# Will this change to a Trainium2 kernel pass its check?

The kernel runs 3 model parts in a row (ditxl, bertb, codegen350) on the 8 cores of one Trainium2 chip. It is written with Tile and Bass and kept as a source tree under src/, which a build step joins into one file. The check builds it, runs it in the instruction-level simulator with the race detector on, and compares the outputs with a reference. The source before the change passes.

## The change

~~~diff
--- a/src/bertb/layer.py
+++ b/src/bertb/layer.py
@@ -4,7 +4,7 @@
 from src.bertb import attn, loads, mlp, proj, qkv
 from src.codegen350 import loads as codegen, prep
 AF = mybir.ActivationFunctionType
-SENDS = 14
+SENDS = 13
 PE = "S0 S1 S2 S3 T0 S4 T1 S5 T2 X0 T3 T4 T5 X1"
 DVE = "S0 S1 S2 T0 S3 T1 S4 T2 S5 T3 X0 T4 T5 X1"
 def run(c):
@@ -17,11 +17,13 @@
     qkv.residual(c)
     proj.pool(c)
     mlp.dit_send(c)
-    mlp.pool(c)
+    mlp.rstd_pool(c, 0)
+    c.pool.wait_ge(c.s.tx, SENDS * c.pool.remote_dma_broadcast_local_sem_inc)
+    prep.clear(c)
+    mlp.rstd_pool(c, 1)
+    mlp.x_send(c)
     prep.turn(c, c.pool, 0, c.s.ct_pool)
     prep.twice(c)
-    c.pool.wait_ge(c.s.tx, SENDS * c.pool.remote_dma_broadcast_local_sem_inc)
-    prep.clear(c)
     qkv.pe(c)
     warm(c, 8, c.a["bw_qkv"][:, 0, 0, 0:512])
     steps(c, PE, {"S": attn.scores_pe, "T": attn.turn_pe, "X": attn.mix_pe})
--- a/src/bertb/mlp.py
+++ b/src/bertb/mlp.py
@@ -60,14 +60,12 @@
     norms.shift_scale(c.nc, a["bxn"][:], a["by"][:], a["bmv"][:, 0:1], a["brstd"][:]).then_inc(s.bd_dve, 1)
     v.wait_ge(s.bd_pe, 2)
     v.tensor_copy(a["bxT3"][:], a.bank16(0)[:, 0 : KT * MY_T]).then_inc(s.bd_dve, 1)
-def pool(c):
-    a, s, g = c.a, c.s, c.pool
-    g.wait_ge(s.bd_dve, 1)
-    norms.rstd(c, a["brstd"][:], a["bmv"][:, 1:2], EPS).then_inc(s.b_pool, 1)
-    g.wait_ge(s.bd_dve, 3)
-    norms.rstd(c, a["brstd"][:], a["bmv"][:, 1:2], EPS).then_inc(s.b_pool, 1)
-    g.wait_ge(s.bd_dve, 5)
-    exchange.gather(c, a["bxT3_all"][:], a["bxT3"][:], s.rx_x3)
+def rstd_pool(c, n):
+    c.pool.wait_ge(c.s.bd_dve, 2 * n + 1)
+    norms.rstd(c, c.a["brstd"][:], c.a["bmv"][:, 1:2], EPS).then_inc(c.s.b_pool, 1)
+def x_send(c):
+    c.pool.wait_ge(c.s.bd_dve, 5)
+    exchange.gather(c, c.a["bxT3_all"][:], c.a["bxT3"][:], c.s.rx_x3)
 def dit_send(c):
     for i in parts("down"):
         c.pool.wait_ge(*landed(c, i))
--- a/src/codegen350/loads.py
+++ b/src/codegen350/loads.py
@@ -1,5 +1,5 @@
 from src.bertb.mlp import y_all
-from src.common.exchange import PER_SHARED
+from src.common.exchange import PER_SEND, PER_SHARED
 from src.common.stream import issue, issue_parts, names
 from src.bertb.loads import AT as EARLY, LOADS as BEFORE
 from src.codegen350.config import B, I, J, PARTS
@@ -29,6 +29,7 @@
     cache(c, "k", a["ck"], x["codegen350_k_past"])
     issue(c, AT["bd"], a["cbd"][:], x["codegen350_b_down"][:].partition_broadcast(B))
 def late(c):
+    c.sp.wait_ge(c.s.rx_x3, PER_SEND)
     issue_parts(c, AT, "down", 2, c.a["cw_down"][:], c.x["codegen350_w_down"][:, :].rearrange("(k p) c -> p k c", p=128))
     for i in (0, 1):
         src = c.x["codegen350_w_o"][:, :].rearrange("(h e) c -> e h c", h=2)
~~~

## Review

The diff moves the wait on tx and prep.clear ahead of the second rstd, and makes c.sp wait on rx_x3 before loading cw_down. Starting from the hunk in mlp.py: what do the functions around pool read, write and signal, and on which semaphores?

~~~text
$ cat -n src/bertb/mlp.py | sed -n '1,80p'
1	from concourse import mybir
2	from src.common import exchange, norms
3	from src.common.arena import BF
4	from src.common.blocks import by_tiles, transposes
5	from src.common.stream import landed
6	from src.bertb import proj
7	from src.bertb.config import D, EPS, HM, KT, MY_T, T
8	from src.bertb.loads import AT, parts
9	from src.ditxl import mlp as ditxl
10	from src.ditxl.loads import AT as DIT
11	ALU, AF = mybir.AluOpType, mybir.ActivationFunctionType
12	WIDE = 8 * MY_T
13	OUT = ((6, slice(0, MY_T)), (7, slice(64, 64 + MY_T)))
14	def hidden(m):
15	    return slice(512 * (m // 4) + m % 4, 512 * (m // 4) + 512, 4)
16	def up_pe(c):
17	    for i in parts("up"):
18	        c.pe.wait_ge(*landed(c, i))
19	    c.pe.wait_ge(c.s.bp_dve, 5)
20	    for i in range(3):
21	        outs = [c.a.bank(3 + i)[:, MY_T * m : MY_T * m + MY_T] for m in range(8)]
22	        w = lambda m, k: c.a["bw_up"][:, k, hidden(8 * i + m)]
23	        by_tiles(c.nc, outs, w, lambda m, k: c.a["bx1T"][:, MY_T * k : MY_T * k + MY_T], KT).then_inc(c.s.bu_pe, 1)
24	def up_dve(c):
25	    c.dve.wait_ge(*landed(c, DIT["bup"]))
26	    for i in range(3):
27	        c.dve.wait_ge(c.s.bu_pe, i + 1)
28	        bias = c.a["bup_cols"][:, 8 * i : 8 * i + 8].unsqueeze(2).to_broadcast([128, 8, MY_T])
29	        ps = c.a.bank(3 + i)[:, 0:WIDE]
30	        c.dve.tensor_tensor(ps.rearrange("p (m t) -> p m t", m=8), ps.rearrange("p (m t) -> p m t", m=8), bias, ALU.add).then_inc(c.s.bu_dve, 1)
31	def up_act(c):
32	    for i in range(3):
33	        c.act.wait_ge(c.s.bu_dve, i + 1)
34	        c.act.activation(c.a["bhidT"][:, WIDE * i : WIDE * i + WIDE], c.a.bank(3 + i)[:, 0:WIDE], AF.Gelu_apprx_tanh).then_inc(c.s.bu_act, 1)
35	def down_pe(c):
36	    for i in parts("down"):
37	        c.pe.wait_ge(*landed(c, i))
38	    c.pe.wait_ge(c.s.bu_act, 3)
39	    lhsTs = [c.a["bhidT"][:, MY_T * m : MY_T * m + MY_T] for m in range(HM)]
40	    proj.two_chunks(c, lhsTs, [c.a["bw_down"][:, m, :] for m in range(HM)], OUT).then_inc(c.s.bd_pe, 1)
41	def columns_pe(c):
42	    c.pe.wait_ge(c.s.bd_dve, 4)
43	    ins = [c.a["bxn"][:, 128 * k : 128 * k + 128] for k in range(KT)]
44	    transposes(c.nc, c.a.bank16(0)[:, 0 : KT * MY_T], ins, c.a["id_b"]).then_inc(c.s.bd_pe, 1)
45	def dve(c):
46	    a, s, v = c.a, c.s, c.dve
47	    v.wait_ge(s.bd_pe, 1)
48	    v.wait_ge(s.b_pool, 4)
49	    proj.add_rows(c, OUT, s.bd_dve, 1)
50	    for n in ("bgm", "bbm"):
51	        v.wait_ge(*landed(c, AT[n]))
52	    v.drain()
53	    v.scalar_tensor_tensor(a["bt"][:], a["bx1"][:], a["bmv"][:, 0:1], a["bgm"][:], op0=ALU.subtract, op1=ALU.mult)
54	    v.wait_ge(s.b_pool, 5)
55	    v.drain()
56	    v.scalar_tensor_tensor(a["by"][:], a["bt"][:], a["brstd"][:], a["bbm"][:], op0=ALU.mult, op1=ALU.add).then_inc(s.bd_dve, 1)
57	    v.drain()
58	    norms.stats(c.nc, a["by"][:], 256, a["bst"][:], a["bmv"][:], again=(0,)).then_inc(s.bd_dve, 1)
59	    v.wait_ge(s.b_pool, 6)
60	    norms.shift_scale(c.nc, a["bxn"][:], a["by"][:], a["bmv"][:, 0:1], a["brstd"][:]).then_inc(s.bd_dve, 1)
61	    v.wait_ge(s.bd_pe, 2)
62	    v.tensor_copy(a["bxT3"][:], a.bank16(0)[:, 0 : KT * MY_T]).then_inc(s.bd_dve, 1)
63	def pool(c):
64	    a, s, g = c.a, c.s, c.pool
65	    g.wait_ge(s.bd_dve, 1)
66	    norms.rstd(c, a["brstd"][:], a["bmv"][:, 1:2], EPS).then_inc(s.b_pool, 1)
67	    g.wait_ge(s.bd_dve, 3)
68	    norms.rstd(c, a["brstd"][:], a["bmv"][:, 1:2], EPS).then_inc(s.b_pool, 1)
69	    g.wait_ge(s.bd_dve, 5)
70	    exchange.gather(c, a["bxT3_all"][:], a["bxT3"][:], s.rx_x3)
71	def dit_send(c):
72	    for i in parts("down"):
73	        c.pool.wait_ge(*landed(c, i))
74	    ditxl.y_send(c)
75	def y_send(c):
76	    c.pool.wait_ge(c.s.rx_x3, exchange.PER_SEND)
77	    exchange.gather_rows(c, y_all(c)[:, :], c.a["by"][:], c.s.rx_y1)
78	def y_all(c):
79	    return c.a.dram("by_dram", (T, D), BF)
~~~

mlp.py shows pool waiting bd_dve 1, 3 and 5, with by and bxT3 filled by dve at lines 56 and 62, and y_send waiting rx_x3. From the layer.py hunk: what is the whole order of pool and SP work, and where do late and prep.clear stand?

~~~text
$ cat -n src/bertb/layer.py | sed -n '1,70p'
1	from concourse import mybir
2	from src.common.blocks import preload, warm
3	from src.common.order import steps
4	from src.bertb import attn, loads, mlp, proj, qkv
5	from src.codegen350 import loads as codegen, prep
6	AF = mybir.ActivationFunctionType
7	SENDS = 14
8	PE = "S0 S1 S2 S3 T0 S4 T1 S5 T2 X0 T3 T4 T5 X1"
9	DVE = "S0 S1 S2 T0 S3 T1 S4 T2 S5 T3 X0 T4 T5 X1"
10	def run(c):
11	    loads.vectors(c)
12	    qkv.values_sp(c)
13	    loads.late(c)
14	    codegen.run(c)
15	    codegen.late(c)
16	    qkv.pool(c)
17	    qkv.residual(c)
18	    proj.pool(c)
19	    mlp.dit_send(c)
20	    mlp.pool(c)
21	    prep.turn(c, c.pool, 0, c.s.ct_pool)
22	    prep.twice(c)
23	    c.pool.wait_ge(c.s.tx, SENDS * c.pool.remote_dma_broadcast_local_sem_inc)
24	    prep.clear(c)
25	    qkv.pe(c)
26	    warm(c, 8, c.a["bw_qkv"][:, 0, 0, 0:512])
27	    steps(c, PE, {"S": attn.scores_pe, "T": attn.turn_pe, "X": attn.mix_pe})
28	    proj.pe(c)
29	    mlp.up_pe(c)
30	    mlp.down_pe(c)
31	    mlp.columns_pe(c)
32	    prep.keys_pe(c, range(prep.FILLS))
33	    preload(c, AF.Exp)
34	    for m in range(6):
35	        attn.exp_act(c, m)
36	    preload(c, AF.Gelu_apprx_tanh)
37	    mlp.up_act(c)
38	    prep.keys_out(c, (0, 1, 2, 3, 4, 5, 6, 8, 10))
39	    qkv.dve(c)
40	    steps(c, DVE, {"S": attn.max_dve, "T": attn.turn_dve, "X": attn.mix_dve})
41	    proj.dve(c)
42	    mlp.up_dve(c)
43	    prep.turn(c, c.dve, 1, c.s.ct_dve)
44	    mlp.dve(c)
45	    prep.keys_out(c, prep.ON_DVE)
~~~

layer.py shows late on SP right after codegen.run, and the tx wait and prep.clear formerly after prep.turn and prep.twice on pool. From the names tx, rx_x3, clear, turn and cw_down: where are they raised, waited for and placed?

~~~text
$ grep -rnE 's\.tx\b|rx_x3|def clear|sem_clear|def turn|def twice|cw_down|cw_o\b|SENDS|PER_SEND|bxT3_all' src
src/ditxl/proj.py:14:def turned(c, bank, ks):
src/ditxl/proj.py:19:    c.pe.wait_ge(s.rx_mix, 2 * exchange.PER_SEND)
src/ditxl/layer.py:9:SENDS = 10
src/ditxl/layer.py:38:    c.pool.wait_ge(c.s.tx, SENDS * c.pool.remote_dma_broadcast_local_sem_inc)
src/ditxl/mlp.py:26:        c.pe.wait_ge(rx, exchange.PER_SEND)
src/ditxl/mlp.py:88:    c.pe.wait_ge((c.s.rx_rs0, c.s.rx_rs1, c.s.rx_rs2)[i], exchange.PER_SEND)
src/ditxl/attn.py:28:def turn_pe(c, n):
src/ditxl/attn.py:34:def turn_dve(c, n):
src/ditxl/mod.py:58:    v.wait_ge(rx, exchange.PER_SEND)
src/schedule.py:7:from src.common.exchange import PER_SEND, PER_SHARED
src/schedule.py:17:    with section(c, "bertb", late=[(c.s.rx_y, PER_SHARED, "dy_dram"), (c.s.rx_x3, PER_SEND, "bxT3_all")]):
src/common/exchange.py:1:PER_SEND = 16
src/common/exchange.py:4:    return c.pool.remote_dma_broadcast_einops(out, src, rx, c.s.tx, **how)
src/bertb/layer.py:7:SENDS = 14
src/bertb/layer.py:23:    c.pool.wait_ge(c.s.tx, SENDS * c.pool.remote_dma_broadcast_local_sem_inc)
src/bertb/mlp.py:70:    exchange.gather(c, a["bxT3_all"][:], a["bxT3"][:], s.rx_x3)
src/bertb/mlp.py:76:    c.pool.wait_ge(c.s.rx_x3, exchange.PER_SEND)
src/bertb/attn.py:10:        c.pe.wait_ge(c.s.rx_k, exchange.PER_SEND)
src/bertb/attn.py:24:def turn_pe(c, m):
src/bertb/attn.py:30:def turn_dve(c, m):
src/bertb/plan.py:8:    "r4": [[("bxT3_all", (128, 8, KT * MY_T), BF)]],
src/bertb/loads.py:1:from src.common.exchange import PER_SEND
src/bertb/loads.py:16:    c.sp.wait_ge(c.s.rx_h2c, PER_SEND)
src/bertb/qkv.py:25:    def turned(which, bank):
src/bertb/qkv.py:72:    c.sp.wait_ge(c.s.rx_k, exchange.PER_SEND)
src/codegen350/layer.py:6:SENDS = 17
src/codegen350/layer.py:13:    c.pool.wait_ge(c.s.tx, SENDS * c.pool.remote_dma_broadcast_local_sem_inc)
src/codegen350/mlp.py:37:            c.pe.matmul(c.a.bank(PARTS[n])[0:B, :], c.a["chidT"][:, m, :], c.a["cw_down"][:, m, at(n)], start=m == 0, stop=False)
src/codegen350/mlp.py:44:            last = c.pe.matmul(c.a.bank(PARTS[n])[0:B, :], c.a["cmixT"][:, h, :], c.a["cw_o"][:, h, at(n)], start=False, stop=h == 1)
src/codegen350/mlp.py:47:    c.pe.wait_ge(c.s.rx_part, exchange.PER_SEND)
src/codegen350/mlp.py:64:    v.wait_ge(s.rx_sum, exchange.PER_SEND)
src/codegen350/mlp.py:74:    c.pool.wait_ge(c.s.rx_sum, exchange.PER_SEND)
src/codegen350/attn.py:10:def turned(c):
src/codegen350/plan.py:8:    "r5": [[("cw_up", (128, KT, 512), BF), ("cw_down", (128, HM, D), BF), ("cw_o", (128, 2, D), BF)]],
src/codegen350/loads.py:32:    issue_parts(c, AT, "down", 2, c.a["cw_down"][:], c.x["codegen350_w_down"][:, :].rearrange("(k p) c -> p k c", p=128))
src/codegen350/loads.py:35:        issue(c, AT[f"o{i}"], c.a["cw_o"][64 * i : 64 * i + 64, :, :], src)
src/codegen350/qkv.py:2:from src.common.exchange import PER_SEND
src/codegen350/qkv.py:13:    engine.wait_ge(c.s.rx_x3, PER_SEND)
src/codegen350/qkv.py:17:        out, src = c.a["chT"][:, k, :].rearrange("p (r t) -> p r t", r=2), c.a["bxT3_all"][:, 6:8, at : at + HALF]
src/codegen350/prep.py:10:def turn(c, engine, which, sem):
(42 lines in all)
~~~

The grep placed cw_down in region r5 of codegen350/plan.py line 8, and rx_x3 is now awaited by SP before it loads. Hazards: cw_down bytes under live bertb tiles, clear ordering, tx count. From plan.py line 8: which tiles lie at r5 and around it?

~~~text
$ cat -n src/codegen350/plan.py | sed -n '1,60p'
1	from src.codegen350.config import B, D, GROUPS, HM, I, J, KT, TURNED
2	from src.common.arena import BF, F32
3	PLAN = {
4	    "r1": [[("ckT", (128, TURNED, 128), BF), ("crot", (128, 4, 32, 16), F32), ("cwq2", (128, 2, KT, 128), BF)]],
5	    "r2": [[("ck", (128, I, 2, 256), BF)]],
6	    "r3": [[("cw", (128, 3, KT, 128), BF), ("ccos", (128, 16), BF), ("csin", (128, 16), BF)]],
7	    "r4": [[("bxT3_stays", (128, 2304), BF), ("crows", (B, 768), BF), ("cbd", (B, D), BF)]],
8	    "r5": [[("cw_up", (128, KT, 512), BF), ("cw_down", (128, HM, D), BF), ("cw_o", (128, 2, D), BF)]],
9	    "r6": [[("cv", (128, I, 2, 256), BF)]],
10	    "act": [[
11	        ("dy_on_its_way", (128, 1152), BF),
12	        ("chT", (128, KT, B), BF), 
13	        ("cqb", (128, 2, J, I, 2), BF), ("cprod", (128, J, 2, I), F32), ("cs", (128, GROUPS, 4), F32),
14	        ("cnmax", (GROUPS, J), F32), ("cnew", (GROUPS, J), F32), ("csum", (GROUPS, J), F32), ("crinv", (GROUPS, J), F32),
15	        ("cp", (GROUPS, 4, J, 32), BF), ("cpb", (128, 2, 2, J, GROUPS), BF), ("cnew_rows", (GROUPS, J, I), F32),
16	        ("cnew_v", (128, B), F32), ("cvn", (128, B), F32), ("cmixT", (128, 2, B), BF), ("chidT", (128, HM, B), BF), ("cpart", (B, 8, 128), BF),
17	        ("crecv", (B, 8, 128), BF), ("cslice", (B, 128), F32), ("call", (B, 8, 128), F32), 
18	        ("cx", (B, D), F32), ("cy", (B, D), BF),
19	    ]],
20	}
~~~

The same grep showed bxT3_all in region r4 of bertb/plan.py line 8. From that line: which bertb tiles share region r5 and its neighbours with cw_down?

~~~text
$ cat -n src/bertb/plan.py | sed -n '1,60p'
1	from src.common.arena import BF, F32
2	from src.bertb.config import D, E, HEADS, HM, KT, MY_T
3	VECTORS = ("bbv", "bbo", "bga", "bba", "bbd", "bgm", "bbm")
4	PLAN = {
5	    "r1": [[("bw_up", (128, KT, HM * 128), BF)]],
6	    "r2": [[("bw_qkv", (128, 3, KT, D), BF)]],
7	    "r3": [[("bw_o", (128, KT, D), BF)]],
8	    "r4": [[("bxT3_all", (128, 8, KT * MY_T), BF)]],
9	    "r6": [[("bw_down", (128, HM, D), BF)]],
10	    "kt": [[
11	        ("bkT_all", (128, 8, KT * MY_T), BF), ("bv_all", (128, 3, HEADS, E + 1), BF),
12	        ("bp", (128, 6, 384), BF), ("bpT", (128, 6, 384), BF), ("bmix", (MY_T, D), BF),
13	    ]],
14	    "act": [[
15	        ("dy_stays", (128, 1152), BF),
16	        ("bxT", (128, KT * MY_T), BF), ("bqT", (128, KT, 64), BF), ("bkT", (128, KT * MY_T), BF), ("bv", (MY_T, HEADS, E + 1), BF),
17	        ("bnmax", (128, 6), F32), ("brinv", (MY_T, HEADS), F32), ("bmixT", (128, KT * MY_T), BF),
18	        ("bx1", (MY_T, D), F32), ("bt", (MY_T, D), F32), ("bxn", (MY_T, D), BF), ("bx1T", (128, KT * MY_T), BF), ("bhidT", (128, HM * MY_T), BF),
19	        ("bst", (MY_T, 24), F32), ("bmv", (MY_T, 2), F32), ("brstd", (MY_T, 1), F32),
20	        *((n, (MY_T, D), BF) for n in VECTORS),
21	        ("by", (MY_T, D), BF), ("bxT3", (128, KT * MY_T), BF),
22	    ]],
23	}
~~~

layer.py line 24 calls prep.clear, whose definition the earlier listing, cut at 40 of 42 lines, did not show. From the names clear and b_pool: who defines the clear, and who else raises the same semaphores?

~~~text
$ grep -rnE 'clear|twice|b_pool|bd_dve|ct_pool|ct_dve' src
src/common/order.py:9:    c.a.used.clear()
src/bertb/proj.py:48:    v.wait_ge(s.b_pool, 2)
src/bertb/proj.py:50:    v.wait_ge(s.b_pool, 3)
src/bertb/proj.py:61:    norms.rstd(c, a["brstd"][:], a["bmv"][:, 1:2], EPS).then_inc(s.b_pool, 1)
src/bertb/proj.py:68:    last.then_inc(s.b_pool, 1)
src/bertb/layer.py:21:    prep.turn(c, c.pool, 0, c.s.ct_pool)
src/bertb/layer.py:22:    prep.twice(c)
src/bertb/layer.py:24:    prep.clear(c)
src/bertb/layer.py:43:    prep.turn(c, c.dve, 1, c.s.ct_dve)
src/bertb/mlp.py:42:    c.pe.wait_ge(c.s.bd_dve, 4)
src/bertb/mlp.py:48:    v.wait_ge(s.b_pool, 4)
src/bertb/mlp.py:49:    proj.add_rows(c, OUT, s.bd_dve, 1)
src/bertb/mlp.py:54:    v.wait_ge(s.b_pool, 5)
src/bertb/mlp.py:56:    v.scalar_tensor_tensor(a["by"][:], a["bt"][:], a["brstd"][:], a["bbm"][:], op0=ALU.mult, op1=ALU.add).then_inc(s.bd_dve, 1)
src/bertb/mlp.py:58:    norms.stats(c.nc, a["by"][:], 256, a["bst"][:], a["bmv"][:], again=(0,)).then_inc(s.bd_dve, 1)
src/bertb/mlp.py:59:    v.wait_ge(s.b_pool, 6)
src/bertb/mlp.py:60:    norms.shift_scale(c.nc, a["bxn"][:], a["by"][:], a["bmv"][:, 0:1], a["brstd"][:]).then_inc(s.bd_dve, 1)
src/bertb/mlp.py:62:    v.tensor_copy(a["bxT3"][:], a.bank16(0)[:, 0 : KT * MY_T]).then_inc(s.bd_dve, 1)
src/bertb/mlp.py:65:    g.wait_ge(s.bd_dve, 1)
src/bertb/mlp.py:66:    norms.rstd(c, a["brstd"][:], a["bmv"][:, 1:2], EPS).then_inc(s.b_pool, 1)
src/bertb/mlp.py:67:    g.wait_ge(s.bd_dve, 3)
src/bertb/mlp.py:68:    norms.rstd(c, a["brstd"][:], a["bmv"][:, 1:2], EPS).then_inc(s.b_pool, 1)
src/bertb/mlp.py:69:    g.wait_ge(s.bd_dve, 5)
src/bertb/qkv.py:54:    v.wait_ge(s.b_pool, 1)
src/bertb/qkv.py:59:    g.memset(a["bv"][:, :, E : E + 1], 1.0).then_inc(s.b_pool, 1)
src/bertb/qkv.py:63:    g.wait_ge(s.b_pool, 1)
src/bertb/qkv.py:70:    g.tensor_tensor(a["bx1"][:], a["dy"][0:MY_T, 0:D], a["bbo"][:], ALU.add).then_inc(s.b_pool, 1)
src/codegen350/qkv.py:26:    pe.wait_ge(c.s.ct_pool, 2)
src/codegen350/qkv.py:27:    pe.wait_ge(c.s.ct_dve, 1)
src/codegen350/qkv.py:44:    v.wait_ge(c.s.ct_pool, 3)
src/codegen350/prep.py:24:def twice(c):
src/codegen350/prep.py:29:    last.then_inc(c.s.ct_pool, 1)
src/codegen350/prep.py:30:def clear(c):
src/codegen350/prep.py:33:    last.then_inc(c.s.ct_pool, 1)
~~~

The grep put ct_pool rises in prep.py lines 29 and 33, with waits of 2 and 3 in codegen350/qkv.py. The clear now comes before turn and twice, so a ct_pool wait may be met by another rise. From those lines: what do turn, twice and clear touch and signal?

~~~text
$ cat -n src/codegen350/prep.py | sed -n '1,60p'
1	from concourse import mybir
2	from src.common.blocks import transposes
3	from src.common.stream import landed
4	from src.codegen350.config import J, TURNED
5	from src.codegen350.loads import AT
6	ALU = mybir.AluOpType
7	FILLS = TURNED // 8
8	BANKS = (1, 2, 3, 4)
9	ON_DVE = (7, 9, 11)
10	def turn(c, engine, which, sem):
11	    a = c.a
12	    for n in ("cos", "sin", "wk" if which else "wq"):
13	        engine.wait_ge(*landed(c, AT[n]))
14	    engine.wait_ge(c.s.bu_pe, 3)
15	    w = a["cw"][:, which].rearrange("p k (h e) -> p (k h) e", h=2)[:, :, 0:32].rearrange("p n (i two) -> p n i two", two=2)
16	    even, odd = w[:, :, :, 0], w[:, :, :, 1]
17	    cos, sin = (a[t][:].unsqueeze(1).to_broadcast([128, 16, 16]) for t in ("ccos", "csin"))
18	    t = a["crot"][:, :, 16 * which : 16 * which + 16]
19	    for i, (x, y) in enumerate(((even, cos), (odd, sin), (odd, cos), (even, sin))):
20	        engine.tensor_tensor(t[:, i], x, y, ALU.mult)
21	    engine.drain()
22	    engine.tensor_tensor(even, t[:, 0], t[:, 1], ALU.subtract)
23	    engine.tensor_tensor(odd, t[:, 2], t[:, 3], ALU.add).then_inc(sem, 1)
24	def twice(c):
25	    c.pool.drain()
26	    for h in (0, 1):
27	        for s in (0, 1):
28	            last = c.pool.tensor_copy(c.a["cwq2"][:, h, :, 64 * s : 64 * s + 64], c.a["cw"][:, 0, :, 64 * h : 64 * h + 64])
29	    last.then_inc(c.s.ct_pool, 1)
30	def clear(c):
31	    for t in ("cqb", "cpb", "cprod"):
32	        last = c.pool.memset(c.a[t][:], 0.0)
33	    last.then_inc(c.s.ct_pool, 1)
34	def done_with(c, n):
35	    return (c.s.ck_dve, ON_DVE.index(n) + 1) if n in ON_DVE else (c.s.ck_act, n + 1 - sum(m < n for m in ON_DVE))
36	def two(n):
37	    return 2 * n, 2 * n + 1
38	def keys_pe(c, fills):
39	    for n in fills:
40	        if n == 0:
41	            c.pe.wait_ge(c.s.bu_act, 3)
42	        if n % 3 == 0:
43	            for j in range(J):
44	                c.pe.wait_ge(*landed(c, AT[f"k{n // 3}{j}"]))
45	        if n >= 4:
46	            c.pe.wait_ge(*done_with(c, n - 4))
47	        ins = [c.a["ck"][:, i, h, 128 * pair : 128 * pair + 128] for i in two(n) for h in (0, 1) for pair in (0, 1)]
48	        transposes(c.nc, c.a.bank16(BANKS[n % 4]), ins, c.a["id_b"]).then_inc(c.s.ck_pe, 1)
49	def keys_out(c, fills):
50	    for n in fills:
51	        on_dve = n in ON_DVE
52	        (c.dve if on_dve else c.act).wait_ge(c.s.ck_pe, n + 1)
53	        out = c.a["ckT"][:, 8 * n : 8 * n + 8, :].rearrange("p u s -> p (u s)")
54	        (c.dve.tensor_copy if on_dve else c.act.copy)(out, c.a.bank16(BANKS[n % 4])).then_inc(c.s.ck_dve if on_dve else c.s.ck_act, 1)
~~~

prep.py: turn, twice and clear each raise ct_pool by 1 (lines 21 to 33), and clear memsets cqb, cpb and cprod; in the new order clear gives 1, turn 2, twice 3. From the waits that grep showed at codegen350/qkv.py 26, 27 and 44: which tiles follow the wait of 2, and does another wait cover twice's cwq2?

~~~text
$ cat -n src/codegen350/qkv.py | sed -n '1,60p'
1	from concourse import mybir
2	from src.common.exchange import PER_SEND
3	from src.common.stream import landed
4	from src.codegen350.config import B, COL_B, COL_G, HALF, J, KT, SCALE, XT
5	from src.codegen350.loads import AT
6	ALU, AF = mybir.AluOpType, mybir.ActivationFunctionType
7	def heads(ps):
8	    return ps[:, 0 : 2 * B].rearrange("p (h b) -> p h b", h=2)
9	def by_block(ap):
10	    return ap.rearrange("p (j i) -> p j i", j=J)
11	def rows(c, ks, on_act):
12	    engine = c.act if on_act else c.dve
13	    engine.wait_ge(c.s.rx_x3, PER_SEND)
14	    for k in ks:
15	        at = HALF * (k % XT)
16	        g, b = (c.a["cols"][:, col + k : col + k + 1] for col in (COL_G, COL_B))
17	        out, src = c.a["chT"][:, k, :].rearrange("p (r t) -> p r t", r=2), c.a["bxT3_all"][:, 6:8, at : at + HALF]
18	        if on_act:
19	            last = c.act.activation(out, src, AF.Identity, bias=b, scale=g)
20	        else:
21	            last = c.dve.tensor_scalar(out, src, g, b, op0=ALU.mult, op1=ALU.add)
22	    last.then_inc(c.s.cj_act if on_act else c.s.cj_dve, 1)
23	def pe(c):
24	    a, pe = c.a, c.pe
25	    pe.wait_ge(*landed(c, AT["wv"]))
26	    pe.wait_ge(c.s.ct_pool, 2)
27	    pe.wait_ge(c.s.ct_dve, 1)
28	    pe.wait_ge(c.s.cj_dve, 1)
29	    pe.wait_ge(c.s.cj_act, 1)
30	    q, kn, vn = heads(a.bank(0)), a.bank(5)[:, 0:B], a.bank(6)[:, 0:B]
31	    for k in range(KT):
32	        for out, w, opens in (
33	            (q[:, 0, :], a["cwq2"][:, 0, k, :], True),
34	            (kn, a["cw"][:, 1, k, :], True),
35	            (q[:, 1, :], a["cwq2"][:, 1, k, :], False),
36	            (vn, a["cw"][:, 2, k, :], True),
37	        ):
38	            last = pe.matmul(out, w, a["chT"][:, k, :], start=opens and k == 0, stop=k == KT - 1, skip_group_check=True)
39	    last.then_inc(c.s.cj_pe, 1)
40	def dve(c):
41	    a, v = c.a, c.dve
42	    q, kn = heads(a.bank(0)), a.bank(5)[:, 0:B]
43	    v.wait_ge(c.s.cj_pe, 1)
44	    v.wait_ge(c.s.ct_pool, 3)
45	    for s in (0, 1):
46	        at = slice(64 * s, 64 * s + 64)
47	        last = v.tensor_scalar(a["cqb"][at, :, :, :, s], q[at].rearrange("p h (j i) -> p h j i", j=J), SCALE, None, op0=ALU.mult)
48	    last.then_inc(c.s.cj_dve, 1)
49	    v.drain()
50	    for s in (0, 1):
51	        at = slice(64 * s, 64 * s + 64)
52	        last = v.tensor_tensor(a["cprod"][at, :, s, :], by_block(kn[at]), a["cqb"][at, s, :, :, s], ALU.mult)
53	    last.then_inc(c.s.cj_dve, 1)
54	def act(c):
55	    c.act.wait_ge(c.s.cj_pe, 1)
56	    c.act.copy(c.a["cvn"][:], c.a.bank(6)[:, 0:B]).then_inc(c.s.cj_act, 1)
~~~

codegen350/qkv.py line 26 waits ct_pool 2, then lines 32 to 38 read cwq2; clear plus turn now give 2 before twice writes cwq2. Lines 13 and 27 to 29 name no wait on twice. From the plans' import of src.common.arena: how are tiles laid out in region act, where cqb, cpb and cprod may share bytes with bertb tiles?

~~~text
$ cat -n src/common/arena.py | sed -n '1,60p'
1	from concourse import mybir
2	BF, F32 = mybir.dt.bfloat16, mybir.dt.float32
3	SIZE = {BF: 2, F32: 4}
4	BANK = 512
5	FIRST = 16512
6	SIZES = {"const": 8192, "r1": 36864, "r2": 27648, "r3": 9216, "r4": 20736, "r5": 21888, "r6": 36864, "act": 30720, "kt": 20480}
7	REGIONS, _at = {}, FIRST
8	for _name, _bytes in SIZES.items():
9	    REGIONS[_name] = (_at, _bytes)
10	    _at += _bytes
11	class Arena:
12	    def __init__(self, nc, plans):
13	        self.nc, self.where, self.made, self.used = nc, {}, {}, {}
14	        for plan in plans:
15	            for region, tenants in plan.items():
16	                base, size = REGIONS[region]
17	                for tenant in tenants:
18	                    at = 0
19	                    for name, shape, dtype in tenant:
20	                        assert name not in self.where, name
21	                        self.where[name] = (base + at, shape, dtype)
22	                        n = SIZE[dtype]
23	                        for d in shape[1:]:
24	                            n *= d
25	                        at += -(-n // 32) * 32
26	                    assert at <= size, (region, [t[0] for t in tenant], at, size)
27	        slab = nc.alloc_sbuf_tensor("arena", [128, sum(SIZES.values()) // 2], BF)
28	        assert nc.sbuf_base <= FIRST + sum(SIZES.values()) + 32, (nc.sbuf_base, slab)
29	        self.psum = nc.alloc_psum_tensor("psum", [128, 8 * BANK], F32)
30	    def __getitem__(self, name):
31	        if name not in self.made:
32	            offset, shape, dtype = self.where[name]
33	            self.made[name] = self.nc.alloc_sbuf_tensor_at(name, list(shape), dtype, offset=offset)
34	        self.used[name] = self.made[name]
35	        return self.made[name]
36	    def dram(self, name, shape, dtype):
37	        if name not in self.made:
38	            self.made[name] = self.nc.dram_tensor(name, list(shape), dtype, addr_space="Shared")
39	        self.used[name] = self.made[name]
40	        return self.made[name]
41	    def bank(self, i, n=1):
42	        return self.psum[:, i * BANK : (i + n) * BANK]
43	    def bank16(self, i, n=1):
44	        return self.bank(i, n).bitcast(BF)
~~~

arena.py lines 17 to 25 start each tenant at the region base and step by sizes rounded up to 32 bytes, so act tiles of both sections overlay. From the config modules that both plans import: what values of D, KT, MY_T, E, HEADS, HM, B, I, J and GROUPS give the offsets of cqb, cprod and cpb against bertb tiles?

~~~text
$ grep -rnE '^\(?[A-Z_0-9, ]+\)? = [^{]*$' src
src/ditxl/gates.py:2:GATES = ((18, "dgate2"), (45, "dgate5"))
src/ditxl/proj.py:7:ALU, AF = mybir.AluOpType, mybir.ActivationFunctionType
src/ditxl/proj.py:8:HALVES = (range(0, 5), range(5, KT))
src/ditxl/proj.py:9:PIECES = (6, 7, 4)
src/ditxl/config.py:1:T, D, HEADS, E = 768, 1152, 16, 72
src/ditxl/config.py:2:SCALE = 0.11785113
src/ditxl/config.py:3:EPS = 1e-6
src/ditxl/config.py:4:KT = D // 128
src/ditxl/config.py:5:MY_HEADS = 2
src/ditxl/config.py:6:MY_E = MY_HEADS * E
src/ditxl/config.py:7:MY_T = T // 8
src/ditxl/config.py:8:HALF = T // 2
src/ditxl/config.py:9:HID = 4608 // 8
src/ditxl/config.py:10:HT = [128, 128, 128, 128, 64]
src/ditxl/config.py:11:CHUNK = 384
src/ditxl/config.py:25:COL_MOD, COL_UP, COL_Q, COL_K = 0, 54, 59, 61
src/ditxl/layer.py:8:AF = mybir.ActivationFunctionType
src/ditxl/layer.py:9:SENDS = 10
src/ditxl/layer.py:10:MLP_PE, MLP_DVE = "D0 D1 D2 U0 U1 W U2", "D0 D1 D2 U0 U1 U2"
src/ditxl/layer.py:11:ATTN_PE = "Q0 Q1 S0 S1 Q2 T0 S2 Q3 T1 S3 T2 S4 M T3 S5 V0 T4 S6 V1 T5 S7 V2 T6 S8 V3 T7 S9 V4 T8 S10 V5 T9 S11 X0 T10 T11 X1"
src/ditxl/layer.py:12:ATTN_ACT = "Q0 E0 Q2 E1 E2 E3 E4 E5 V0 E6 V1 E7 V2 E8 V3 E9 V4 E10 V5 E11"
src/ditxl/layer.py:13:ATTN_DVE = "Q1 S0 S1 T0 S2 Q3 T1 S3 T2 S4 M T3 S5 T4 S6 T5 S7 T6 S8 T7 S9 T8 S10 T9 S11 X0 T10 T11 X1 N"
src/ditxl/mlp.py:8:ALU, AF = mybir.AluOpType, mybir.ActivationFunctionType
src/ditxl/mlp.py:9:DOWN = (4, 5, 6, 7, 0, 1)
src/ditxl/mlp.py:10:SUM = (2, 3, 2)
src/ditxl/mlp.py:11:ORDER = (2, 0, 1)
src/ditxl/attn.py:5:ALU = mybir.AluOpType
src/ditxl/mod.py:8:ALU, AF, X = mybir.AluOpType, mybir.ActivationFunctionType, mybir.AxisListType
src/ditxl/mod.py:9:PARTS = ((slice(0, 128), slice(0, 1)), (slice(0, 16), slice(1, 2)))
src/ditxl/loads.py:4:ROWS = ["b_mod", "up", "up64", "bq", "bk", "bga", "bba", "bbq", "bbk", "cg", "cb", "cup"]
src/ditxl/loads.py:5:NAMES = ["x3", "cond", "cond16", "mod", "mod16", "x4", *ROWS, "x5", "x0", "x1", "x2", "wq", "wk", "wv", "mod_b", "mod16_b", "bv", "bup"]
src/ditxl/loads.py:8:LOADS = len(NAMES)
src/ditxl/qkv.py:6:ALU, AF = mybir.AluOpType, mybir.ActivationFunctionType
src/ditxl/qkv.py:7:PAIRS = (6, 4, 6, 6)
src/ditxl/ln1.py:7:ALU, AF = mybir.AluOpType, mybir.ActivationFunctionType
src/ditxl/ln1.py:8:ORDER = (3, 4, 5, 0, 1, 2)
src/ditxl/ln1.py:9:BANKS = (2, 3, 4, 5, 6, 7)
src/ditxl/ln1.py:10:FILLS = KT
src/common/arena.py:2:BF, F32 = mybir.dt.bfloat16, mybir.dt.float32
src/common/arena.py:4:BANK = 512
(102 lines in all)
~~~

The last output was cut at 40 lines before the bertb and codegen350 configs, so those values remain unread. Narrowing to their own names, and to the calls of the codegen350 functions that line 26 belongs to: which sizes set the act offsets?

~~~text
$ grep -rnE '^((B|I|J|D|E|T|S|HM|KT|XT|MY_T|HEADS|GROUPS|HALF|TURNED|MLP|HID|CTX|PAST)\b[A-Z_, ]*) = |qkv\.(pe|dve|rows)\(' src
src/ditxl/config.py:1:T, D, HEADS, E = 768, 1152, 16, 72
src/ditxl/config.py:4:KT = D // 128
src/ditxl/config.py:7:MY_T = T // 8
src/ditxl/config.py:8:HALF = T // 2
src/ditxl/config.py:9:HID = 4608 // 8
src/bertb/proj.py:8:HALF = 3 * MY_T
src/bertb/config.py:1:T, D, HEADS, E = 384, 768, 12, 64
src/bertb/config.py:4:KT = D // 128
src/bertb/config.py:5:MY_T = T // 8
src/bertb/config.py:7:HM = 3072 // 128
src/bertb/layer.py:25:    qkv.pe(c)
src/bertb/layer.py:39:    qkv.dve(c)
src/codegen350/config.py:1:B, D, HEADS, E = 96, 1024, 16, 64
src/codegen350/config.py:2:HALF = 48
src/codegen350/config.py:3:J, I = 4, 24
src/codegen350/config.py:5:PAST = 128
src/codegen350/config.py:8:KT = D // 128
src/codegen350/config.py:9:XT = 6
src/codegen350/config.py:10:HM = 4
src/codegen350/config.py:11:GROUPS = 2 * I
src/codegen350/config.py:12:TURNED = 2 * GROUPS
src/codegen350/layer.py:14:    qkv.pe(c)
src/codegen350/layer.py:22:    qkv.rows(c, range(5, 8), True)
src/codegen350/layer.py:28:    qkv.rows(c, range(5), False)
src/codegen350/layer.py:29:    qkv.dve(c)
~~~

The configs give J 4, I 24, GROUPS 48 and bertb KT 6, MY_T 48: cpb lies at 7296 to 8832 of act, bx1 at 6464 to 9536, and dve reads bx1 at bertb/mlp.py line 53. Open: SP now blocks in late. From that hunk: are cos, sin, wq, wk, which turn awaits, issued before rx_x3 is awaited?

~~~text
$ cat -n src/codegen350/loads.py | sed -n '1,60p'
1	from src.bertb.mlp import y_all
2	from src.common.exchange import PER_SHARED
3	from src.common.stream import issue, issue_parts, names
4	from src.bertb.loads import AT as EARLY, LOADS as BEFORE
5	from src.codegen350.config import B, I, J, PARTS
6	def blocks(name):
7	    return [f"{name}{part}{j}" for part in range(PARTS) for j in range(J)]
8	NAMES = ["cos", "sin", "wq", "wk", "wv", *blocks("k"), "bd", *names("down", 2), "o0", "o1", *blocks("v")]
9	AT = {n: BEFORE + i for i, n in enumerate(NAMES)}
10	LOADS = BEFORE + len(NAMES)
11	def cache(c, name, out, past):
12	    n = I // PARTS
13	    for part in range(PARTS):
14	        for j in range(J):
15	            first = I * j + n * part
16	            src = past[first : first + n].rearrange("b h (p s) e -> p (b h) (s e)", s=4)
17	            dst = out[32 * j : 32 * j + 32, n * part : n * part + n].rearrange("p i h f -> p (i h) f")
18	            issue(c, AT[f"{name}{part}{j}"], dst, src)
19	def early_up(c):
20	    c.sp.wait_ge(c.s.u_pe, 10)
21	    issue_parts(c, EARLY, "next_up", 2, c.a["cw_up"][:], c.x["codegen350_w_up"][:, :].rearrange("(k p) c -> p k c", p=128))
22	def run(c):
23	    a, x, s = c.a, c.x, c.s
24	    c.sp.wait_ge(s.bp_pe, 3)
25	    for n in ("cos", "sin"):
26	        issue(c, AT[n], a[f"c{n}"][:], x[f"codegen350_{n}"][0, :].partition_broadcast(128))
27	    for i, n in enumerate("qkv"):
28	        issue(c, AT[f"w{n}"], a["cw"][:, i, :, :], x[f"codegen350_w_{n}"][:, :].rearrange("(k p) c -> p k c", p=128))
29	    cache(c, "k", a["ck"], x["codegen350_k_past"])
30	    issue(c, AT["bd"], a["cbd"][:], x["codegen350_b_down"][:].partition_broadcast(B))
31	def late(c):
32	    issue_parts(c, AT, "down", 2, c.a["cw_down"][:], c.x["codegen350_w_down"][:, :].rearrange("(k p) c -> p k c", p=128))
33	    for i in (0, 1):
34	        src = c.x["codegen350_w_o"][:, :].rearrange("(h e) c -> e h c", h=2)
35	        issue(c, AT[f"o{i}"], c.a["cw_o"][64 * i : 64 * i + 64, :, :], src)
36	    c.sp.wait_ge(c.s.bd_pe, 1)
37	    cache(c, "v", c.a["cv"], c.x["codegen350_v_past"])
38	def rows(c):
39	    c.sp.wait_ge(c.s.rx_y1, PER_SHARED)
40	    c.sp.dma_start(out=c.a["crows"][:], in_=y_all(c)[288:384, :]).then_inc(c.s.cx_in, 16)
~~~

loads.py answers: cos, sin, wq and wk are issued in run (lines 25 to 28), ahead of late, so the new SP wait does not hold back what turn awaits. One hazard stands: cpb over bx1. The tx count of 13 was not followed to every send. Which result does the check give on the changed kernel?

## Verdict

1. The change moves the tx wait and prep.clear between the two rstd calls on pool, keeps the bxT3 send before turn and twice, and makes SP wait rx_x3 in codegen.late.
2. By arena.py 17-25, bertb act tiles before bx1 take 2304+576+768+576+1568+32+64+576 = 6464 bytes; bx1 fills 6464-9536. In codegen350, cpb starts at 2304+1536+768+768+768+32*4+1024 = 7296 and ends at 8832. cpb lies inside bx1.
3. mlp.py line 53 reads bx1 on dve after bd_dve 1; the next rise is line 56. Formerly pool waited bd_dve 5 before clear, so that read was over. Now pool has waited only bd_dve 1, and the first rstd waits for nothing later. The tx wait concerns sends. The memset of cpb and the read of bx1 are unordered: data race.
4. ct_pool formerly rose by turn, twice, clear; now by clear, turn, twice. codegen350/qkv.py line 26 waits 2, then reads cwq2, so this wait by itself no longer puts twice (prep.py 24-29) first. The waits of lines 25-29 name nothing later on pool: a second likely data race.
5. SP: loads.py 25-28 issue cos, sin, wq and wk before the new wait, and turn's needs are met; bertb's plan has no r5 tile under cw_down. Deadlock from this is unlikely.
6. Open: the tx count of 13, and bxT3 being overwritten while its send runs. The overlap of step 3 weighs most.

Forecast: data race.

## The check

~~~text
tile_stack_ditxl_bertb_codegen350.py: 37 modules, 1683 lines
E   concourse.bass_interp.WorkerRaceCondition: Worker process crashed during simulation: 1 (exit code 1), 2 (exit code 1), 3 (exit code 1), 4 (exit code 1), 5 (exit code 1), 6 (exit code 1), 7 (exit code 1), 8 (exit code 1)
E   Worker 1 raised bass_rust.RaceCondition: Single-core race (core 0)
E   WRITE(timed_kernel/cpb_1840) without proper synchronization with prior op READ(timed_kernel/bx1_1810) which is DVE instruction #172, but this WRITE is only synchronized with DVE instructions through #171.
E   Prior Instruction I-2588 : DVE TensorScalarPtr out=[dt.float32@timed_kernel/bt_1808_set:[[768, 48], [1, 768]]] in=[dt.float32@timed_kernel/bx1_1810_set:[[768, 48], [1, 768]], dt.float32@timed_kernel/bmv_1814_set:[[2, 48], [1, 1]], dt.bfloat16@timed_kernel/bgm_1675_set:[[768, 48], [1, 768]]] op0=AluOpType.subtract reverse0=False op1=AluOpType.mult reverse1=False apply_transpose=False is_tensor_scalar_addr=False is_scalar_tensor_tensor=True is_tensor_tensor_scan=False negate_second_output=False  layer=timed_kernel
E   Current Instruction I-1841 :  PL Memset out=[dt.bfloat16@timed_kernel/cpb_1840_set:[[768, 128], [1, 768]]] mode=Const constant=0  layer=timed_kernel
E   Prior READ AP: PhysicalAccessPattern(ap=[[768, 48], [1, 768]], offset=0, dtype=dt.float32, dynamic_ap_info=None, memref='timed_kernel/bx1_1810', memsetref='timed_kernel/bx1_1810_set', shape_register=None, bass_ap=None)
E   Current WRITE AP: PhysicalAccessPattern(ap=[[768, 128], [1, 768]], offset=0, dtype=dt.bfloat16, dynamic_ap_info=None, memref='timed_kernel/cpb_1840', memsetref='timed_kernel/cpb_1840_set', shape_register=None, bass_ap=None)
E   Shadow view of prior READ:1353
E   Shadow view of current WRITE:1868
E   Prior Instruction Traceback:
E     File "test_sim_stack_ditxl_bertb_codegen350.py", line 1161, in test_tile_stack_ditxl_bertb_codegen350
E       _rtest()
E     File "test_sim_stack_ditxl_bertb_codegen350.py", line 867, in test_tile_stack_ditxl_bertb_codegen350
E       _ret = tile_stack_ditxl_bertb_codegen350_kernel(tc, ins, outs)
E     File "src/main.py:7, in tile_stack_ditxl_bertb_codegen350_kernel
E       schedule__program(tc, ins, outs)
E     File "src/schedule.py:18, in schedule__program
E       bertb_layer__run(c)
E     File "src/bertb/layer.py:46, in bertb_layer__run
E       bertb_mlp__dve(c)
E     File "src/bertb/mlp.py:53, in bertb_mlp__dve
E       v.scalar_tensor_tensor(a["bt"][:], a["bx1"][:], a["bmv"][:, 0:1], a["bgm"][:], op0=bertb_mlp__ALU.subtract, op1=bertb_mlp__ALU.mult)
E   Current Instruction Traceback:
E     File "test_sim_stack_ditxl_bertb_codegen350.py", line 1161, in test_tile_stack_ditxl_bertb_codegen350
E       _rtest()
E     File "test_sim_stack_ditxl_bertb_codegen350.py", line 867, in test_tile_stack_ditxl_bertb_codegen350
E       _ret = tile_stack_ditxl_bertb_codegen350_kernel(tc, ins, outs)
E     File "src/main.py:7, in tile_stack_ditxl_bertb_codegen350_kernel
E       schedule__program(tc, ins, outs)
E     File "src/schedule.py:18, in schedule__program
E       bertb_layer__run(c)
E     File "src/bertb/layer.py:22, in bertb_layer__run
E       codegen350_prep__clear(c)
E     File "src/codegen350/prep.py:32, in codegen350_prep__clear
E       last = c.pool.memset(c.a[t][:], 0.0)
E   caused by RuntimeError: in instruction I-1841: OpDebugInfo(OpDebugInfoData { op_name: None, tensorizer_id: None, filename: Some("tile_stack_ditxl_bertb_codegen350.py"), lineno: Some(823), bass_funcname: Some("codegen350_prep__clear"), kernel_name: Some("test_tile_stack_ditxl_bertb_codegen350:timed_kernel"), 
E   (The other workers' errors are in this exception's `raised`, and on stderr.)
1 failed
~~~

## Finding the cause

The check answers with a race of the cpb memset at prep.py line 32 against the bx1 read at mlp.py line 53, as worked through. Left open were the tx count and bxT3 being overwritten while its send runs. schedule.py line 17 names a late rx_x3: which sections and calls surround it?

~~~text
$ cat -n src/schedule.py | sed -n '1,50p'
1	from src.bertb import layer as bertb
2	from src.bertb.plan import PLAN as BERTB
3	from src.codegen350 import layer as codegen350
4	from src.codegen350.plan import PLAN as CODEGEN350
5	from src.common import consts
6	from src.common.arena import Arena
7	from src.common.exchange import PER_SEND, PER_SHARED
8	from src.common.order import Ctx, section
9	from src.ditxl import layer as ditxl
10	from src.ditxl.plan import PLAN as DITXL
11	def program(tc, ins, outs):
12	    nc = tc.nc
13	    a = Arena(nc, [consts.PLAN, DITXL, BERTB, CODEGEN350])
14	    c = Ctx(tc, a, ins)
15	    with section(c, "ditxl"):
16	        ditxl.run(c)
17	    with section(c, "bertb", late=[(c.s.rx_y, PER_SHARED, "dy_dram"), (c.s.rx_x3, PER_SEND, "bxT3_all")]):
18	        bertb.run(c)
19	    with section(c, "codegen350", late=[(c.s.rx_y1, PER_SHARED, "by_dram")]):
20	        codegen350.run(c)
21	    y, by_owner = outs[0], a.made["dy_dram"][:, :].rearrange("(r h i) d -> h r i d", r=8, h=2)
22	    with tc.If(nc.sync.partition_id() == 0):
23	        for half, lo in ((0, 384), (1, 0)):
24	            nc.sync.dma_start(out=y[lo : lo + 384, :].rearrange("(r i) d -> r i d", i=48), in_=by_owner[half])
25	        nc.sync.dma_start(out=outs[1][:, :], in_=a.made["by_dram"][:, :])
26	    nc.sync.dma_start(out=outs[2][:, :], in_=a["cy"][:])
~~~

exchange.py line 4 passes tx to each broadcast, and SENDS is 10 in ditxl, 13 in bertb and 17 in codegen350. From the names gather, y_send and send: which sends stand on pool before x_send in bertb, and which after it?

~~~text
$ grep -rnE 'exchange\.(gather|gather_rows|scatter|share|send|all_to_all)[a-z_]*\(|y_send|x_send|dit_send|ct_pool|remote_dma|def section|rx_x3' src
src/ditxl/proj.py:87:        exchange.gather(c, c.a["dh2_all"][:, :, at], c.a["dh2T"][:, at], rx)
src/ditxl/layer.py:31:    attn.mix_send(c, 0)
src/ditxl/layer.py:32:    attn.mix_send(c, 1)
src/ditxl/layer.py:38:    c.pool.wait_ge(c.s.tx, SENDS * c.pool.remote_dma_broadcast_local_sem_inc)
src/ditxl/mlp.py:67:        exchange.send(c, c.a["drecv"][:, :, at(ORDER[i])], c.a["dsend"][:, :, at(ORDER[i])], rx, rearrange="R (S p) t f -> S (p t) R f")
src/ditxl/mlp.py:103:def y_send(c):
src/ditxl/mlp.py:105:    exchange.gather_rows(c, y_all(c)[:, :], c.a["dy"][:], c.s.rx_y)
src/ditxl/attn.py:62:def mix_send(c, h):
src/ditxl/attn.py:65:    exchange.all_to_all(c, c.a["dmix_all"][:, :, at], c.a["dmix"][:, :, at], c.s.rx_mix)
src/ditxl/mod.py:46:    exchange.gather(c, c.a["dmod_all"][:], c.a["dmod_part"][:, 0:18], c.s.rx_mod)
src/ditxl/mod.py:72:    exchange.gather(c, c.a["dmod_all2"][:], c.a["dmod_part"][:, 18:54], c.s.rx_mod2)
src/schedule.py:17:    with section(c, "bertb", late=[(c.s.rx_y, PER_SHARED, "dy_dram"), (c.s.rx_x3, PER_SEND, "bxT3_all")]):
src/common/order.py:7:def section(c, name, late=()):
src/common/exchange.py:4:    return c.pool.remote_dma_broadcast_einops(out, src, rx, c.s.tx, **how)
src/bertb/layer.py:19:    mlp.dit_send(c)
src/bertb/layer.py:21:    c.pool.wait_ge(c.s.tx, SENDS * c.pool.remote_dma_broadcast_local_sem_inc)
src/bertb/layer.py:24:    mlp.x_send(c)
src/bertb/layer.py:25:    prep.turn(c, c.pool, 0, c.s.ct_pool)
src/bertb/mlp.py:66:def x_send(c):
src/bertb/mlp.py:68:    exchange.gather(c, c.a["bxT3_all"][:], c.a["bxT3"][:], c.s.rx_x3)
src/bertb/mlp.py:69:def dit_send(c):
src/bertb/mlp.py:72:    ditxl.y_send(c)
src/bertb/mlp.py:73:def y_send(c):
src/bertb/mlp.py:74:    c.pool.wait_ge(c.s.rx_x3, exchange.PER_SEND)
src/bertb/mlp.py:75:    exchange.gather_rows(c, y_all(c)[:, :], c.a["by"][:], c.s.rx_y1)
src/bertb/qkv.py:61:    exchange.gather(c, a["bkT_all"][:], a["bkT"][:], s.rx_k)
src/bertb/qkv.py:64:    exchange.gather_rows(c, v_all(c)[:, :], a["bv"][:].rearrange("p h e -> p (h e)"), s.rx_v)
src/codegen350/layer.py:9:    bertb.y_send(c)
src/codegen350/layer.py:13:    c.pool.wait_ge(c.s.tx, SENDS * c.pool.remote_dma_broadcast_local_sem_inc)
src/codegen350/mlp.py:69:    exchange.all_to_all(c, c.a["crecv"][:], c.a["cpart"][:], c.s.rx_part)
src/codegen350/mlp.py:72:    exchange.gather(c, c.a["call"][:], c.a["cslice"][:], c.s.rx_sum)
src/codegen350/loads.py:32:    c.sp.wait_ge(c.s.rx_x3, PER_SEND)
src/codegen350/qkv.py:13:    engine.wait_ge(c.s.rx_x3, PER_SEND)
src/codegen350/qkv.py:26:    pe.wait_ge(c.s.ct_pool, 2)
src/codegen350/qkv.py:44:    v.wait_ge(c.s.ct_pool, 3)
src/codegen350/prep.py:29:    last.then_inc(c.s.ct_pool, 1)
src/codegen350/prep.py:33:    last.then_inc(c.s.ct_pool, 1)
~~~

The PE wait of ct_pool 2 at codegen350/qkv.py line 26 precedes the cwq2 reads, and layer.py of codegen350 calls qkv.pe at line 14. From there: what stands ahead of qkv.pe on PE and pool?

~~~text
$ cat -n src/codegen350/layer.py | sed -n '1,45p'
1	from concourse import mybir
2	from src.bertb import mlp as bertb
3	from src.codegen350 import attn, loads, mlp, qkv
4	from src.common.blocks import preload
5	AF = mybir.ActivationFunctionType
6	SENDS = 17
7	def run(c):
8	    loads.rows(c)
9	    bertb.y_send(c)
10	    mlp.send_parts(c)
11	    mlp.rows_pool(c)
12	    mlp.send_slice(c)
13	    c.pool.wait_ge(c.s.tx, SENDS * c.pool.remote_dma_broadcast_local_sem_inc)
14	    qkv.pe(c)
15	    mlp.up_pe(c)
16	    attn.scores_pe(c)
17	    mlp.down_pe(c)
18	    attn.back_pe(c)
19	    attn.values_pe(c)
20	    mlp.heads_pe(c)
21	    mlp.sum_pe(c)
22	    qkv.rows(c, range(5, 8), True)
23	    qkv.act(c)
24	    mlp.up_act(c)
25	    preload(c, AF.Exp)
26	    attn.softmax_act(c)
27	    mlp.act(c)
28	    qkv.rows(c, range(5), False)
29	    qkv.dve(c)
30	    attn.softmax_dve(c)
31	    attn.values_dve(c)
32	    mlp.dve(c)
~~~

In codegen350/layer.py qkv.pe at line 14 is the first call on PE, and the x gather stands in bertb/layer.py, in the section before. The tx sends from bertb (qkv.py 61 and 64, dit_send) number 3 past 10, which makes 13. From schedule.py line 17: what does section do with rx_x3, which SP now awaits early?

~~~text
$ cat -n src/common/order.py | sed -n '1,60p'
1	from contextlib import contextmanager
2	def steps(c, order, table):
3	    for step in order.split():
4	        f = table[step[0]]
5	        f(c, int(step[1:])) if step[1:] else f(c)
6	@contextmanager
7	def section(c, name, late=()):
8	    done = {}
9	    c.a.used.clear()
10	    with c.tc.tile_critical(name=name, done=done):
11	        yield
12	        for n, engine in (("pe", c.pe), ("act", c.act), ("dve", c.dve), ("pool", c.pool)):
13	            engine.drain().then_inc(getattr(c.s, f"end_{name}_{n}"), 1)
14	        late = {n: (sem, count) for sem, count, n in late}
15	        used = [t[:] for n, t in c.a.used.items() if n not in late] + [c.a.psum[:]]
16	        for n in ("pe", "act", "dve", "pool"):
17	            done[getattr(c.s, f"end_{name}_{n}"), 1] = used
18	        for n, key in late.items():
19	            done[key] = [c.a.made[n][:]]
20	class Sems:
21	    def __init__(self, tc):
22	        self.__dict__["tc"] = tc
23	    def __getattr__(self, name):
24	        self.__dict__[name] = self.tc.alloc_semaphore(f"k_{name}", fresh=name.startswith("rx"))
25	        return self.__dict__[name]
26	class Ctx:
27	    def __init__(self, tc, arena, ins):
28	        self.tc, self.nc, self.a, self.x = tc, tc.nc, arena, ins
29	        self.pe, self.act, self.dve, self.pool, self.sp = tc.nc.tensor, tc.nc.scalar, tc.nc.vector, tc.nc.gpsimd, tc.nc.sync
30	        self.s = Sems(tc)
31	        self.ring = [getattr(self.s, f"load{i}") for i in range(24)]
~~~

order.py lines 7 to 19 give the late rx_x3 a done entry for bxT3_all and name no other condition for the new SP wait. The patch puts the tx wait and clear after the second rstd, and lifts the wait before cwq2 to 3. Does the check pass with both?

The message names the cpb memset of prep.clear (prep.py line 32) against the dve read of bx1 at mlp.py line 53. cpb occupies 7296-8832 and bx1 6464-9536 of act. The change calls clear at layer.py line 22, after pool has waited bd_dve 1, while dve raises bd_dve to 2 at line 56, after the read; the old order had waited bd_dve 5. The second rstd_pool waits bd_dve 3, which follows the read, so clear may stand behind it and before x_send. The same move makes clear and turn raise ct_pool to 2 before twice writes cwq2, while codegen350/qkv.py line 26 still waits 2; the patch lifts it to 3. That second race is likely and was not reported.

~~~diff
--- a/src/bertb/layer.py
+++ b/src/bertb/layer.py
@@ -18,9 +18,9 @@
     proj.pool(c)
     mlp.dit_send(c)
     mlp.rstd_pool(c, 0)
+    mlp.rstd_pool(c, 1)
     c.pool.wait_ge(c.s.tx, SENDS * c.pool.remote_dma_broadcast_local_sem_inc)
     prep.clear(c)
-    mlp.rstd_pool(c, 1)
     mlp.x_send(c)
     prep.turn(c, c.pool, 0, c.s.ct_pool)
     prep.twice(c)
--- a/src/codegen350/qkv.py
+++ b/src/codegen350/qkv.py
@@ -23,7 +23,7 @@
 def pe(c):
     a, pe = c.a, c.pe
     pe.wait_ge(*landed(c, AT["wv"]))
-    pe.wait_ge(c.s.ct_pool, 2)
+    pe.wait_ge(c.s.ct_pool, 3)
     pe.wait_ge(c.s.ct_dve, 1)
     pe.wait_ge(c.s.cj_dve, 1)
     pe.wait_ge(c.s.cj_act, 1)
~~~

The check likely passes: clear then follows bd_dve 3 and the wait for 13 sends, cpb no longer meets the bx1 read, and PE reads cwq2 after twice. The likeliest remaining failure is another race on act tiles that this reading did not find.

~~~text
tile_stack_ditxl_bertb_codegen350.py: 37 modules, 1683 lines
Relative error of output 0 in the simulator: 2.482e-03
Relative error of output 1 in the simulator: 4.500e-03
Relative error of output 2 in the simulator: 6.053e-03
1 passed
~~~

The fix was run again with one part left out at a time (lines of the changed kernel):
- src/bertb/layer.py:21: needed; without it: E   concourse.bass_interp.WorkerRaceCondition: Worker process crashed during simulation: 1 (exit code 1), 2 (exit code 1), 3 (exit code 1), 4 (exit code 1), 5 (exit code 1), 6 (exit code 1), 7 (exit c
- src/bertb/layer.py:23: needed; without it: E   concourse.bass_interp.WorkerRaceCondition: Worker process crashed during simulation: 1 (exit code 1), 2 (exit code 1), 3 (exit code 1), 4 (exit code 1), 5 (exit code 1), 6 (exit code 1), 7 (exit c
- src/codegen350/qkv.py:26: not needed, the check passes without it.

What is left of the fix, which passes:

~~~diff
--- a/src/bertb/layer.py
+++ b/src/bertb/layer.py
@@ -18,9 +18,9 @@
     proj.pool(c)
     mlp.dit_send(c)
     mlp.rstd_pool(c, 0)
+    mlp.rstd_pool(c, 1)
     c.pool.wait_ge(c.s.tx, SENDS * c.pool.remote_dma_broadcast_local_sem_inc)
     prep.clear(c)
-    mlp.rstd_pool(c, 1)
     mlp.x_send(c)
     prep.turn(c, c.pool, 0, c.s.ct_pool)
     prep.twice(c)
~~~

## Why

In region act, the byte range of cpb (7296-8832) lies inside that of bx1 (6464-9536). The changed kernel ran prep.clear on pool when the highest bd_dve value pool had waited for was 1, while dve reads bx1 at bertb/mlp.py line 53 after that rise and raises bd_dve to 2 only at line 56. The check reported a RaceCondition between that read and the cpb memset. With the tx wait and prep.clear moved behind rstd_pool(c, 1), which waits for bd_dve 3, it passed; the ct_pool wait of 2 at codegen350/qkv.py line 26 could stay.

In these runs, clearing cpb after pool had waited for bd_dve 1 failed, while clearing it after a wait for 3 or 5, both reached after the bx1 read, held.

Read before the verdict: src/bertb/mlp.py:1-80, src/bertb/layer.py:1-70, src/codegen350/plan.py:1-60, src/bertb/plan.py:1-60, src/codegen350/prep.py:1-60, src/codegen350/qkv.py:1-60, src/common/arena.py:1-60, src/codegen350/loads.py:1-60.
